# Will this change to a Trainium2 kernel pass its check?

The kernel runs 3 model parts in a row (pythia, phi, minicpm) on the 8 cores of one Trainium2 chip. It is written with Tile and Bass and kept as a source tree under src/, which a build step joins into one file. The check builds it, runs it in the instruction-level simulator with the race detector on, and compares the outputs with a reference. The source before the change passes.

## The change

~~~diff
--- a/src/common/exchange.py
+++ b/src/common/exchange.py
@@ -83,22 +83,11 @@
                     pieces = flow.pieces + sum(len(to(0)) for of, to in sends if of is flow)
                     self.cc.wait_inc(flow.slot, pieces * arm.arrivals(), acquire=buffers)
             if last:
-                told = self.told + sum(len(to(0)) for _, to in sends) + (getattr(self, "probed", 0) if arm.rank == 4 else 0)
+                told = self.told + sum(len(to(0)) for _, to in sends)
                 self._settle(told * arm.engines(arm.rank, 0) if arm.rank else 0)
         for flow, pieces in sends:
             flow.pieces += len(pieces(0))
             self.told += len(pieces(0))
-    def probe(self, k, flow, there, here, junk, who=4):
-        self.sources += [here]
-        for arm in arms(self.tc, ENG.Pool):
-            if arm.rank == who:
-                self._send(flow, there[0:1, 0:1], here, arm, 0)
-            elif arm.rank == 0:
-                self.cc.wait_inc(flow.slot, arm.engines(who, 0), acquire=[there])
-        for arm in arms(self.tc, ENG.DVE):
-            if arm.rank == 0:
-                k.dve.tensor_copy(out=junk, in_=there)
-        self.probed = getattr(self, "probed", 0) + 1
     def all_to_root(self, flow, pieces, masks, arrived):
         self.sources += [here for _, here in pieces(0)]
         union = 0
--- a/src/minicpm/attention.py
+++ b/src/minicpm/attention.py
@@ -4,7 +4,7 @@
 from src.common.softmax import exponentials, negated_max_of, row_max, total_and_inverse
 from src.minicpm import loads
 from src.minicpm.cache import (
-    new_context, new_exponential, new_latent, new_latent_columns, new_latent_norm, new_scores, rot_evacuations,
+    new_context, new_exponential, new_latent, new_latent_columns, new_latent_norm, new_scores,
 )
 from src.minicpm.config import B, C, DOWN_EARLY, H, HL, ROW, SCALE
 def receive_queries(k, warm):
@@ -84,7 +84,6 @@
     new_latent(k)
     rope_scores(k, 0)
     new_latent_norm(k)
-    rot_evacuations(k, 1, "aa")
     for g in range(4):
         scores(k, 0, g)
         maximum(k, 0, g)
@@ -102,9 +101,10 @@
         maximum(k, 1, g)
     negated_max(k, 1)
 def att2(k):
-    for groups, engines in (((0, 1), "aa"), ((2, 3), "vv")):
+    for n, (groups, engines) in enumerate((((0, 1), "aa"), ((2, 3), "vv"))):
         weight_transposes(k, 0, groups)
         weight_evacuations(k, 0, groups, engines)
+        k.wait(f"weights{n}")
         for s in range(2):
             context(k, 0, s, groups)
         if groups[0] == 0:
@@ -118,6 +118,7 @@
     weight_transposes(k, 1, (0, 1))
     weight_evacuations(k, 1, (0, 1), "vv")
     normalize_context(k, 0)
+    k.wait("weights2")
     context(k, 1, 0, (0, 1))
     weight_transposes(k, 1, (2,))
     weight_evacuations(k, 1, (2,), "va")
--- a/src/minicpm/cache.py
+++ b/src/minicpm/cache.py
@@ -1,5 +1,5 @@
 from src.common import pipeline
-from src.common.base import ALU, AX, CORES, F32, P
+from src.common.base import ACT, ALU, AX, CORES, F32, P
 from src.common.norm import inverse_rms
 from src.common.pe import turn
 from src.common.softmax import exponentials
@@ -58,8 +58,8 @@
         k.dve.tensor_reduce(k.ssq[:, pair : pair + 1], _new_rows(k, pair)[:, C + ROT :], AX.X, ALU.add)
     inverse_rms(k, k.rst[:], k.ssq[:], C, EPS, by_exp=True)
     for pair in range(2):
-        latent, factor = _new_rows(k, pair)[:, 0:C], k.rst[:, pair : pair + 1]
-        k.dve.scalar_tensor_tensor(k.nlat[:, pair, 0:C], latent, factor, k.gcb[:], ALU.mult, ALU.mult)
+        k.act.activation(k.nraw[:, pair], _new_rows(k, pair)[:, 0:C], ACT.Copy, scale=k.rst[:, pair : pair + 1])
+        k.mul("p", k.nlat[:, pair, 0:C], k.nraw[:, pair], k.gcb[:])
         k.copy("a", k.nlat[:, pair, C:], _new_rows(k, pair)[:, C : C + ROT])
 def new_latent_columns(k):
     columns = k.whole("columns")[:, 384:396]
--- a/src/minicpm/config.py
+++ b/src/minicpm/config.py
@@ -30,7 +30,8 @@
 ROW_SIN = ROW_COS + 32
 ROW_END = ROW_SIN + 32
 WARM = {
-    "queries": 5, "before the mix": 3, "mix": 2, "x2": 8, "activation": 3, "shares": 6,
+    "queries": 4, "weights0": 2, "weights1": 1, "weights2": 1, "before the mix": 5, "mix": 2, "x2": 8, "activation": 3,
+    "shares": 6,
 }
 SHARDS = shards(
     columns=("w_q", "w_kv", "w_o", "w_gate", "w_up"), rows=("w_down",),
--- a/src/minicpm/front.py
+++ b/src/minicpm/front.py
@@ -94,9 +94,10 @@
     absorb_w_uk(k)
     send_queries(k)
 def keys(k):
-    left = rot_evacuations(k, 0, "va")
+    left = rot_evacuations(k, 0, "aa")
     k.stream.run("minicpm_main", loads.gate_up(k, range(GATED[1], len(GATE_UP))), left, row=GATE_ROW)
     rot_transposes(k, 1)
     early_latents(k, range(BL))
+    rot_evacuations(k, 1, "aa")
     new_latent_rows(k)
 
--- a/src/minicpm/plan.py
+++ b/src/minicpm/plan.py
@@ -60,6 +60,7 @@
     "dexp": held([B, CORES * KV + 2 * KV], "keys att0"),
     "ssq": held([P, 2], "att0", F32),
     "rst": held([P, 2], "att0", F32),
+    "nraw": held([P, 2, C], "att0", F32),
     "nlat": held([P, 2, C + ROT], "att0 att2"),
     "ncol": held([P, 2, 6], "att0"),
     "snew": held([P, 2], "att0 att2", F32),
@@ -96,7 +97,8 @@
 BANKS = {
     "whole": (0, 1, 2, 3, 4, 5, 6, 7),
     "wait": {
-        "queries": 0, "before the mix": 5, "mix": 2, "x2": 0, "activation": 2, "shares": 0,
+        "queries": 0, "weights0": 2, "weights1": 1, "weights2": 4, "before the mix": 5, "mix": 2, "x2": 0,
+        "activation": 2, "shares": 0,
     },
     "rows": 0,
     "w_uk": (4, 5),
--- a/src/pythia/down.py
+++ b/src/pythia/down.py
@@ -1,5 +1,5 @@
 from src.common import pipeline
-from src.common.base import CORES, F32, OWN, P, PARTS, chunk_columns
+from src.common.base import CORES, OWN, P, PARTS, chunk_columns
 from src.common.exchange import GatheredRows, Rows, hand_on
 from src.common.partials import pull
 from src.common.pe import accumulate
@@ -59,8 +59,6 @@
         done[hands.full, full + len(chunks)] = [k.wo[2], k.wdn[len(DOWN) - 1], k.mixT, k.mixR, *k.hid]
         done[hands.free, len(chunks)].append(part)
 def tell(k, i):
-    if i < 3:
-        k.xch.probe(k, k.xch.flow(), k.probe[i][:], k.part[i % 2][0:1, 0, 4, 0:2].bitcast(F32), k.pjunk[:])
     k.told[i] = k.xch.flow()
     k.xch.tell(k.told[i], k.part[i % 2][:])
 def mine(k, i):
@@ -83,8 +81,8 @@
     return k.rows_of[i].store(k.xch, k.sp, k.out[i * P : (i + 1) * P, :])
 def down(k):
     k.rows_of = [*(Rows(x[:]) for x in k.heir.x), *(GatheredRows(k, k.own, n) for n in range(NT - HANDED))]
-    shared = [mine(k, i) for i in range(NT)] + [rows.whole for rows in k.rows_of] + [t[:] for t in k.probe]
-    k.xch.open(shared, 3 * NT + 3, own_barrier=True)
+    shared = [mine(k, i) for i in range(NT)] + [rows.whole for rows in k.rows_of]
+    k.xch.open(shared, 3 * NT, own_barrier=True)
     project(k, 0)
     bias_sum(k, k.bias[:], k.bias16[:])
     k.told = {}
--- a/src/pythia/plan.py
+++ b/src/pythia/plan.py
@@ -42,8 +42,6 @@
     **{f"part{n}": held([P, CORES, PARTS, OW], "down end") for n in range(2)},
     **{f"mine{i}": held([P, OWN], "down end") for i in range(HANDED)},
     **{f"own{n}": held([P, OWN], "down end") for n in range(NT - HANDED)},
-    **{f"probe{n}": held([1, 1], "down end", F32) for n in range(3)},
-    "pjunk": held([1, 1], "down end", F32),
     "bias16": held([P, 2, OWN], "rest down"),
     "bias": held([P, OWN], "down end", F32),
     "xcols": held([P, NT, OWN], "rest end"),
~~~

## Review

The diff removes probe() from src/common/exchange.py and its probe calls, its count 3 * NT + 3 and its tiles from src/pythia/down.py and src/pythia/plan.py; it also adds nraw and three WARM points. Which lines of src/ still name probe, nraw, nlat, rot_evacuations, WARM or k.wait, and who opens, tells and settles?

~~~text
$ grep -rnE 'probe|pjunk|nraw|nlat|rot_evacuations|WARM|\.wait\(|def wait|\.told|_settle|xch\.open|"wait"' src
src/pythia/down.py:63:        k.xch.probe(k, k.xch.flow(), k.probe[i][:], k.part[i % 2][0:1, 0, 4, 0:2].bitcast(F32), k.pjunk[:])
src/pythia/down.py:64:    k.told[i] = k.xch.flow()
src/pythia/down.py:65:    k.xch.tell(k.told[i], k.part[i % 2][:])
src/pythia/down.py:70:    k.xch.hear(k.told[i])
src/pythia/down.py:86:    shared = [mine(k, i) for i in range(NT)] + [rows.whole for rows in k.rows_of] + [t[:] for t in k.probe]
src/pythia/down.py:87:    k.xch.open(shared, 3 * NT + 3, own_barrier=True)
src/pythia/down.py:90:    k.told = {}
src/pythia/config.py:26:WARM = {"statistics": 24, "more statistics": 10, "second gains": 1}
src/pythia/layer.py:12:    TILES, BANKS, SHARDS, WARM = plan.TILES, plan.BANKS, config.SHARDS, config.WARM
src/pythia/plan.py:45:    **{f"probe{n}": held([1, 1], "down end", F32) for n in range(3)},
src/pythia/plan.py:46:    "pjunk": held([1, 1], "down end", F32),
src/common/layer.py:28:        return [self.mm(out, zeros(self, P), moving, start=True) for _ in range(self.WARM[wait])]
src/common/exchange.py:23:        self.triggers, self.sources, self.told, self.counted = [], [], 0, 0
src/common/exchange.py:86:                told = self.told + sum(len(to(0)) for _, to in sends) + (getattr(self, "probed", 0) if arm.rank == 4 else 0)
src/common/exchange.py:87:                self._settle(told * arm.engines(arm.rank, 0) if arm.rank else 0)
src/common/exchange.py:90:            self.told += len(pieces(0))
src/common/exchange.py:91:    def probe(self, k, flow, there, here, junk, who=4):
src/common/exchange.py:101:        self.probed = getattr(self, "probed", 0) + 1
src/common/exchange.py:119:            self._settle((self.told * arm.engines(arm.rank, 0) if arm.rank else 0) + union.bit_count())
src/common/exchange.py:121:        assert not self.told
src/common/exchange.py:125:    def _settle(self, told):
src/phi/config.py:30:WARM = {}
src/phi/layer.py:65:    k.xch.open(arrivals, TT + 2 + TT + TT + k.heir.FLOWS, counted=2, pulled=[t[:] for t in k.partial])
src/phi/layer.py:73:    TILES, BANKS, SHARDS, WARM = plan.TILES, plan.BANKS, config.SHARDS, config.WARM
src/minicpm/mix.py:59:    k.wait("before the mix")
src/minicpm/mix.py:61:    k.wait("mix")
src/minicpm/mix.py:69:    waiting = k.wait("x2")
src/minicpm/config.py:32:WARM = {
src/minicpm/layer.py:27:    TILES, BANKS, SHARDS, WARM = plan.TILES, plan.BANKS, config.SHARDS, config.WARM
src/minicpm/layer.py:58:    def wait(self, name, moving=None):
src/minicpm/layer.py:59:        return self.idle(self.whole("wait", name), name, moving)
src/minicpm/front.py:6:from src.minicpm.cache import early_latents, new_latent_rows, rot_evacuations, rot_transposes
src/minicpm/front.py:97:    left = rot_evacuations(k, 0, "va")
src/minicpm/plan.py:63:    "nlat": held([P, 2, C + ROT], "att0 att2"),
src/minicpm/plan.py:98:    "wait": {
src/minicpm/attention.py:7:    new_context, new_exponential, new_latent, new_latent_columns, new_latent_norm, new_scores, rot_evacuations,
src/minicpm/attention.py:83:    receive_queries(k, k.wait("queries", k.qe[:].rearrange("p n i m -> p (n i m)")))
src/minicpm/attention.py:87:    rot_evacuations(k, 1, "aa")
src/minicpm/ffn.py:86:    k.wait("activation")
src/minicpm/ffn.py:90:    k.wait("shares")
(45 lines in all)
~~~

The grep showed probe used in src/pythia/down.py and src/common/exchange.py, and k.wait leading to BANKS "wait" in src/minicpm/plan.py. Hazards: warm banks 2, 1 and 4 over live PSUM tiles, and SBUF placement of nraw. What banks and lives do the tiles and banks of src/minicpm/plan.py give?

~~~text
$ cat -n src/minicpm/plan.py | sed -n '48,127p'
48	    "rab": held([B, HQ], "ready project", F32),
49	    "rat": held([HQ, B], "project", F32),
50	    "wukt": held([HE, HL, 2, P], "ready project"),
51	    "qpart": held([P, QW], "project"),
52	    "qt": held([HQ, HL * B], "project"),
53	    "qsend": held([B, HL * ROW], "project ffn"),
54	    "kvsend": held([B, KV], "project ffn"),
55	    "qrecv": held([B, HL * ROW], "meet att0"),
56	    "kvrecv": held([B, KV], "meet keys"),
57	    "nrow": held([B, KV], "keys", F32),
58	    "nturn": held([B, ROT], "keys", F32),
59	    "nsq": held([B, KV], "keys", F32),
60	    "dexp": held([B, CORES * KV + 2 * KV], "keys att0"),
61	    "ssq": held([P, 2], "att0", F32),
62	    "rst": held([P, 2], "att0", F32),
63	    "nlat": held([P, 2, C + ROT], "att0 att2"),
64	    "ncol": held([P, 2, 6], "att0"),
65	    "snew": held([P, 2], "att0 att2", F32),
66	    "qe": held([P, 2, BL, 64], "ready att2"),
67	    "qr": held([P, BL, 64], "ready att2"),
68	    **{f"kt{i}": held([P, ST, P, 2], f"keys att{i // 2}") for i in range(BL)},
69	    "rott": held([P, BL * 4, P], "keys att1"),
70	    "pm": held([P, 8, P, 2], "att1 att2"),
71	    **{f"ptw{i}": held([P, 2, 8, H, 2], "att2") for i in range(2)},
72	    **{f"mx{i}": held([P, 4], "att0 att2", F32) for i in range(2)},
73	    **{f"m4{i}": held([P, 1], "att0 att2", F32) for i in range(2)},
74	    **{f"nb{i}": held([P, 1], "att0 att2", F32) for i in range(2)},
75	    **{f"sums{i}": held([P, 5], "att0 att2", F32) for i in range(2)},
76	    **{f"total{i}": held([P, 1], "att0 att2", F32) for i in range(2)},
77	    **{f"rs{i}": held([P, 1], "att0 att2", F32) for i in range(2)},
78	    **{f"rsb{i}": held([P, 2, H], "att0 att2", F32) for i in range(2)},
79	    **{f"dg{i}": held([P, 2, H], "att0 att2") for i in range(2)},
80	    "ctxt": held([P, 2, BL, H], "att0 values"),
81	    "mixrow": held([P, 640], "values ffn"),
82	    "mixt": held([P, 5, 4, B], "mix"),
83	    "part": held([P, NL], "mix ffn"),
84	    "x2s": held([B, KD, B], "mix ffn"),
85	    "h2t": held([P, KD, B], "ffn"),
86	    "sq2": held([P, KD, B], "ffn"),
87	    "sqs": held([P, B], "ffn"),
88	    "r2": held([P, 1], "ffn", F32),
89	    "gz": held([P, 224], "values ffn", F32),
90	    "hid": held([P, 224], "ffn"),
91	    "hidt": held([P, KT_F // 2, B], "ffn", F32),
92	    "hidr": held([REM, B], "ffn"),
93	    "psend": held([P, CORES, NB], "ffn"),
94	    "fin": held([P, NB], "ffn"),
95	}
96	BANKS = {
97	    "whole": (0, 1, 2, 3, 4, 5, 6, 7),
98	    "wait": {
99	        "queries": 0, "before the mix": 5, "mix": 2, "x2": 0, "activation": 2, "shares": 0,
100	    },
101	    "rows": 0,
102	    "w_uk": (4, 5),
103	    "rms": 7,
104	    "new": 3,
105	    "queries": (0, 4),
106	    "turned": 1,
107	    "absorbed": (6, 1),
108	    "rope": 2,
109	    "keys": (0, 5),
110	    "staging": (((4, 3), (6, 1)), ((7, 2), (4, 3)), ((6, 1), (7, 2)), ((4, 3), (6, 1))),
111	    "position": (7, 4),
112	    "columns": 7,
113	    "received": (2, 6, 0),
114	    "scores": ((0, 1, 2, 3), (4, 5, 6, 7)),
115	    "weights": {(0, 0): (0, 1), (0, 2): (2, 3), (1, 0): (1, 3), (1, 2): (4, 5), (1, 3): (1, 3)},
116	    "context": (0, 2),
117	    "reciprocals": (2, 6),
118	    "heads": (0, 1, 2),
119	    "mix": (7, 0, 1, 3, 4),
120	    "w_o": (2, 6),
121	    "x2": (3, 4),
122	    "gate_up": 5,
123	    "squares": 7,
124	    "down": (2, 7, 0),
125	    "out": 6,
126	}
~~~

The diff places the three new waits in att2 of src/minicpm/attention.py. Which banks do the scores, transposes and contexts hold?

~~~text
$ cat -n src/minicpm/attention.py | sed -n '8,87p'
8	)
9	from src.minicpm.config import B, C, DOWN_EARLY, H, HL, ROW, SCALE
10	def receive_queries(k, warm):
11	    regions = [k.whole16("received", n)[:, 0 : HL * B] for n in range(3)]
12	    rope, *lat = [region.rearrange("p (h r i) -> p h r i", h=HL, r=CORES) for region in regions]
13	    flat = lambda out: out.rearrange("p r i -> p (r i)")
14	    pairs = [
15	        (flat(rope[rows, h]), k.qrecv[:, ROW * h + C : ROW * h + ROW]) for rows in GROUPS for h in range(HL)
16	    ]
17	    pairs += [
18	        (flat(lat[n][:, h]), k.qrecv[:, ROW * h + P * n : ROW * h + P * n + P]) for n in range(2) for h in range(HL)
19	    ]
20	    turn(k, pairs, k.ident[0:B, 0:B])
21	    for letter, dst, src in (("a", k.qr[:], rope), ("v", k.qe[:, 0], lat[0]), ("a", k.qe[:, 1], lat[1])):
22	        dst = dst[:, :, 0:H].rearrange("p i (h r) -> p i h r", r=CORES)
23	        inst = k.copy(letter, dst, src.rearrange("p h r i -> p i h r"))
24	        free_of(k.tc, inst, warm, "PE runs it ahead of the transposes copied here")
25	def scores_bank(k, pair, g):
26	    return k.whole("scores", [pair, g])
27	def rope_scores(k, pair):
28	    for s in range(2):
29	        i = 2 * pair + s
30	        for g in ((1, 2, 3, 0), (0, 1, 2, 3))[pair]:
31	            rows = GROUPS[g]
32	            keys = k.rott[rows, 4 * i : 4 * i + 4, :].rearrange("p n s -> p (n s)")
33	            k.mm(scores_bank(k, pair, g)[64 * s : 64 * s + 64, :], k.qr[rows, i, :], keys, start=True)
34	def scores(k, pair, g):
35	    for n in range(2):
36	        for s in range(2):
37	            i = 2 * pair + s
38	            k.mm(scores_bank(k, pair, g)[64 * s : 64 * s + 64, :], k.qe[:, n, i, :], k.kt[i][:, g::4, :, n])
39	def maximum(k, pair, g):
40	    row_max(k, k.mx[pair][:, g : g + 1], scores_bank(k, pair, g))
41	def negated_max(k, pair):
42	    negated_max_of(k, k.nb[pair][:], k.mx[pair][:], k.snew[:, pair : pair + 1], SCALE, k.m4[pair][:])
43	def pair_exponentials(k, pair, g):
44	    src = scores_bank(k, pair, g).rearrange("q (b u p) -> q b p u", b=2, u=2)
45	    exponentials(k, k.pm[:, 2 * g : 2 * g + 2], src, k.nb[pair][:], SCALE, sums=k.sums[pair][:, g : g + 1])
46	def softmax_sums(k, pair):
47	    k.dve.tensor_scalar(k.dg[pair][:], k.idp[:], k.sums[pair][:, 4:5], None, ALU.mult)
48	    total_and_inverse(k, k.total[pair][:], k.rs[pair][:], k.sums[pair][:])
49	def weight_bank(k, pair, groups, s):
50	    return k.whole("weights", [(pair, groups[0]), s])
51	def weight_transposes(k, pair, groups):
52	    for g in groups:
53	        for b in (2 * g, 2 * g + 1):
54	            for s in range(2):
55	                rows, col = slice(64 * s, 64 * s + H), H * (b - 2 * groups[0])
56	                words = k.pm[rows, b].rearrange("q p u -> q (p u)").bitcast(F32)
57	                k.tr(weight_bank(k, pair, groups, s)[:, col : col + H], words, k.identf[rows, rows])
58	def weight_evacuations(k, pair, groups, engines):
59	    first, n = 2 * groups[0], 2 * len(groups)
60	    for s in range(2):
61	        dst = k.ptw[pair][:, s, first : first + n].rearrange("p b m u -> p (b m u)").bitcast(F32)
62	        k.copy(engines[s], dst, weight_bank(k, pair, groups, s)[:, 0 : n * H])
63	def context_bank(k, pair):
64	    return k.whole("context", pair)[:, 0 : 4 * H].rearrange("c (k s m) -> c k s m", k=2, s=2)
65	def context(k, pair, s, groups):
66	    ptw, i, out = k.ptw[pair], 2 * pair + s, context_bank(k, pair)
67	    for g in groups:
68	        for b in (2 * g, 2 * g + 1):
69	            for u in range(2):
70	                t = 4 * (2 * (b % 2) + u) + g
71	                for n in range(2):
72	                    start = (s, b, u, n) == (0, 0, 0, 0)
73	                    k.mm(out[:, n, s, :], k.lat[i][:, t, n::2], ptw[:, s, b, :, u], start=start)
74	def spread_reciprocals(k, pair):
75	    out = k.whole("reciprocals", pair)[:, 0:P]
76	    k.tr(out, k.rs[pair][:].to_broadcast([P, P]), k.identf[:])
77	    k.copy("v", k.rsb[pair][:], out.rearrange("c (s m) -> c s m", s=2)[:, :, 0:H])
78	def normalize_context(k, pair):
79	    for n in range(2):
80	        out = k.ctxt[:, n, 2 * pair : 2 * pair + 2, :]
81	        k.mul("v", out, context_bank(k, pair)[:, n], k.rsb[pair][:])
82	def att0(k):
83	    receive_queries(k, k.wait("queries", k.qe[:].rearrange("p n i m -> p (n i m)")))
84	    new_latent(k)
85	    rope_scores(k, 0)
86	    new_latent_norm(k)
87	    rot_evacuations(k, 1, "aa")
~~~

The lines gave scores pair 0 banks 0 to 3, scores pair 1 banks 4 to 7, weights (0, 0) 0 and 1, (0, 2) 2 and 3, (1, 0) 1 and 3, contexts 0 and 2; the warm banks are 2, 1 and 4. In which order do exponentials, transposes and contexts run around the new waits?

~~~text
$ cat -n src/minicpm/attention.py | sed -n '82,142p'
82	def att0(k):
83	    receive_queries(k, k.wait("queries", k.qe[:].rearrange("p n i m -> p (n i m)")))
84	    new_latent(k)
85	    rope_scores(k, 0)
86	    new_latent_norm(k)
87	    rot_evacuations(k, 1, "aa")
88	    for g in range(4):
89	        scores(k, 0, g)
90	        maximum(k, 0, g)
91	        if g == 1:
92	            new_latent_columns(k)
93	    new_scores(k)
94	    negated_max(k, 0)
95	def att1(k):
96	    k.stream.run("minicpm_down_early", loads.w_down(k, range(DOWN_EARLY)))
97	    for g in range(4):
98	        pair_exponentials(k, 0, g)
99	    rope_scores(k, 1)
100	    for g in range(4):
101	        scores(k, 1, g)
102	        maximum(k, 1, g)
103	    negated_max(k, 1)
104	def att2(k):
105	    for groups, engines in (((0, 1), "aa"), ((2, 3), "vv")):
106	        weight_transposes(k, 0, groups)
107	        weight_evacuations(k, 0, groups, engines)
108	        for s in range(2):
109	            context(k, 0, s, groups)
110	        if groups[0] == 0:
111	            new_exponential(k, 0)
112	    softmax_sums(k, 0)
113	    for g in range(4):
114	        pair_exponentials(k, 1, g)
115	    new_exponential(k, 1)
116	    new_context(k, 0)
117	    spread_reciprocals(k, 0)
118	    weight_transposes(k, 1, (0, 1))
119	    weight_evacuations(k, 1, (0, 1), "vv")
120	    normalize_context(k, 0)
121	    context(k, 1, 0, (0, 1))
122	    weight_transposes(k, 1, (2,))
123	    weight_evacuations(k, 1, (2,), "va")
124	    context(k, 1, 1, (0, 1))
125	    weight_transposes(k, 1, (3,))
126	    weight_evacuations(k, 1, (3,), "va")
127	    softmax_sums(k, 1)
128	    context(k, 1, 0, (2,))
129	    context(k, 1, 1, (2,))
130	    spread_reciprocals(k, 1)
131	    context(k, 1, 0, (3,))
132	    context(k, 1, 1, (3,))
133	    new_context(k, 1)
134	    normalize_context(k, 1)
~~~

The two listings of attention.py held k.pm, k.snew and new_latent calls. The diff's nraw is written in cache.py, and the moved rot_evacuations call lives in front.py. Which banks and tiles do rot_transposes, rot_evacuations and new_latent_rows use, and on which engines?

~~~text
$ cat -n src/minicpm/cache.py | sed -n '1,80p'
1	from src.common import pipeline
2	from src.common.base import ALU, AX, CORES, F32, P
3	from src.common.norm import inverse_rms
4	from src.common.pe import turn
5	from src.common.softmax import exponentials
6	from src.minicpm.config import B, C, EPS, H, KV, ROT, SCALE
7	def rot_transposes(k, pair):
8	    slots = lambda n: k.rot[pair][:, 4 * n : 4 * n + 4, :].rearrange("p t r -> p (t r)")
9	    turn(k, [(k.whole16("keys", pair)[:, P * n : P * n + P], slots(n)) for n in range(8)])
10	def rot_evacuations(k, pair, engines):
11	    src = k.whole16("keys", pair).rearrange("p (u n i s) -> p u i n s", u=2, n=4, i=2)
12	    dst = k.rott[:, 8 * pair : 8 * pair + 8, :].rearrange("p (i n) (s u) -> p u i n s", i=2, u=2)
13	    return [k.copy(engines[u], dst[:, u], src[:, u]) for u in range(2)][-1]
14	def _half(half):
15	    return [4 * n + 2 * half + j for n in range(4) for j in range(2)]
16	def lat_transposes(k, i, half):
17	    for n, t in enumerate(_half(half)):
18	        words = k.lat[i][:, t, :].bitcast(F32)
19	        for g in range(2):
20	            rows, out = slice(64 * g, 64 * g + 64), k.whole("staging", [i, half, g])
21	            last = k.tr(out[:, 64 * n : 64 * n + 64], words[rows, :], k.identf[rows, rows])
22	    return last
23	def lat_evacuation(k, i, half, g, letter):
24	    words = k.kt[i][:].rearrange("w t p k -> w t (p k)").bitcast(F32)
25	    dst = words.rearrange("w (n h j) p -> w h n j p", h=2, j=2)[:, half]
26	    src = k.whole("staging", [i, half, g]).rearrange("w (n j s) -> w n j s", j=2, s=64)
27	    return k.copy(letter, dst[:, :, :, 64 * g : 64 * g + 64], src)
28	def early_latents(k, sequences):
29	    halves = [(i, half) for i in sequences for half in range(2)]
30	    def step(i, half):
31	        fill = lambda: lat_transposes(k, i, half)
32	        drain = lambda g, letter: lat_evacuation(k, i, half, g, letter)
33	        banks = [k.banks[n] for n in k.bank_number("staging", [i, half])] if (i, half) in halves[-3:] else []
34	        return fill, drain, banks + ([k.kt[i]] if half else [])
35	    whole = [*(k.lat[i] for i in sequences), k.identf]
36	    pipeline.run_halves(k, "early_latents", [step(*half) for half in halves], 3, whole)
37	def new_latent_rows(k):
38	    raw, rope, spread = k.kvrecv, KV - ROT, [B, CORES, KV]
39	    out, squares = k.dexp[:, 0 : CORES * KV].rearrange("q (r j) -> q r j", r=CORES), k.dexp[:, CORES * KV :]
40	    k.mul("p", k.nrow[:], raw[:], k.cm[:])
41	    k.mul("p", k.nturn[:, 0:16], raw[:, rope + 16 : KV], k.sm[:, 0:16])
42	    k.mul("p", k.nturn[:, 16:32], raw[:, rope : rope + 16], k.sm[:, 16:32])
43	    k.add("p", k.nrow[:, rope:], k.nrow[:, rope:], k.nturn[:])
44	    ranks = k.ranks[:].unsqueeze(2).to_broadcast(spread)
45	    k.mul("p", out, k.nrow[:].unsqueeze(1).to_broadcast(spread), ranks)
46	    k.mul("p", k.nsq[:], raw[:], k.lm[:])
47	    k.mul("p", k.nsq[:], k.nsq[:], raw[:])
48	    k.copy("p", squares[:, 0:KV], k.nsq[:])
49	    k.pool.tensor_tensor(out=squares[:, KV:], in0=k.nsq[:], in1=squares[:, 0:KV], op=ALU.subtract)
50	def _new_rows(k, pair):
51	    return k.whole("position", pair)[:, 0 : C + ROT + 2 * KV]
52	def new_latent(k):
53	    for pair in range(2):
54	        sel = k.sel[:, 2 * pair : 2 * pair + 2, :].rearrange("q s m -> q (s m)")
55	        k.mm(_new_rows(k, pair), sel, k.dexp[:], start=True)
56	def new_latent_norm(k):
57	    for pair in range(2):
58	        k.dve.tensor_reduce(k.ssq[:, pair : pair + 1], _new_rows(k, pair)[:, C + ROT :], AX.X, ALU.add)
59	    inverse_rms(k, k.rst[:], k.ssq[:], C, EPS, by_exp=True)
60	    for pair in range(2):
61	        latent, factor = _new_rows(k, pair)[:, 0:C], k.rst[:, pair : pair + 1]
62	        k.dve.scalar_tensor_tensor(k.nlat[:, pair, 0:C], latent, factor, k.gcb[:], ALU.mult, ALU.mult)
63	        k.copy("a", k.nlat[:, pair, C:], _new_rows(k, pair)[:, C : C + ROT])
64	def new_latent_columns(k):
65	    columns = k.whole("columns")[:, 384:396]
66	    for pair in range(2):
67	        for n, cols in enumerate((slice(0, C, 2), slice(1, C, 2), slice(C + ROT - P, C + ROT))):
68	            out = columns[:, 6 * pair + 2 * n : 6 * pair + 2 * n + 2]
69	            k.mm(out, k.nlat[:, pair, cols], k.ident[:, 0:P:64], start=pair == 0 and n == 0)
70	    k.copy("a", k.ncol[:].rearrange("p a b -> p (a b)"), columns)
71	def new_scores(k):
72	    out = k.whole("columns")
73	    for s in range(2):
74	        rows = slice(64 * s, 64 * s + 64)
75	        for pair in range(2):
76	            for n in range(2):
77	                col = k.ncol[:, pair, 2 * n + s : 2 * n + s + 1]
78	                k.mm(out[rows, pair : pair + 1], k.qe[:, n, 2 * pair + s, :], col, start=pair == 0 and n == 0)
79	    for s in range(2):
80	        rows = slice(64 * s, 64 * s + 64)
~~~

The first grep listed probe and tell in src/pythia/down.py between lines 63 and 87; in the diff, rank 0's wait_inc in probe acquires the probe tile, which its DVE then copies. In what order do the probe, the pulls and the reuse of part0 and part1 stand?

~~~text
$ cat -n src/pythia/down.py | sed -n '36,112p'
36	    i, done, full, hands = first // PARTS, {}, 0, k.hands
37	    tokens, part = slice(i * P, (i + 1) * P), k.part[i % 2]
38	    def products(features, weights, start=False, stop=False):
39	        return [k.pe.matmul(acc[:], features, chunk_columns(weights, c), start=start, stop=stop) for acc, c in chunks]
40	    with k.tc.tile_critical(name="down_last", done=done):
41	        steps = [(k.mixT[:, j, tokens], k.wo[j][:]) for j in range(2)]
42	        steps += [(k.hid[f][:, tokens], DOWN.of(k.wdn, f)) for f in range(NF)]
43	        free = {0: k.wo[0], 1: k.wo[1]} | {b + 1: k.wdn[n] for n, (_, b) in enumerate(DOWN.cuts)}
44	        for n, (features, weights) in enumerate(steps[:-1]):
45	            *_, last = products(features, weights, start=n == 0)
46	            if n in free:
47	                last.then_inc(hands.full, 1)
48	                full += 1
49	                done[hands.full, full] = [free[n]]
50	        for rank in pe_arms(k.nc):
51	            if owns_rest(rank, i):
52	                products(k.mixR[:, tokens], k.wo[2][:])
53	        for inst in products(*steps[-1], stop=True):
54	            inst.then_inc(hands.full, 1)
55	        for n, (acc, c) in enumerate(chunks):
56	            k.act.wait_ge(hands.full, full + n + 1)
57	            k.copy("a", part[:, :, c, :], acc[:]).then_inc(hands.free, 1)
58	            done[hands.free, n + 1] = [acc]
59	        done[hands.full, full + len(chunks)] = [k.wo[2], k.wdn[len(DOWN) - 1], k.mixT, k.mixR, *k.hid]
60	        done[hands.free, len(chunks)].append(part)
61	def tell(k, i):
62	    if i < 3:
63	        k.xch.probe(k, k.xch.flow(), k.probe[i][:], k.part[i % 2][0:1, 0, 4, 0:2].bitcast(F32), k.pjunk[:])
64	    k.told[i] = k.xch.flow()
65	    k.xch.tell(k.told[i], k.part[i % 2][:])
66	def mine(k, i):
67	    return k.mine[i][:] if i < HANDED else k.rows_of[i].mine
68	def sum_tile(k, i):
69	    out, letter = mine(k, i), "v" if i < HANDED else "p"
70	    k.xch.hear(k.told[i])
71	    pull(k, k.xch.flow(), out, k.part[i % 2])
72	    k.add(letter, k.work[:], out, k.bias[:])
73	    k.add(letter, out, k.work[:], k.xcols[:, i])
74	def leave(k, i, **last):
75	    rows, flow = k.rows_of[i], k.xch.flow()
76	    if i < HANDED:
77	        hand_on(k, flow, rows.whole, mine(k, i))
78	        store(k, i)
79	    else:
80	        rows.keep(k.pool)
81	        k.xch.to_root([(flow, rows.pieces(0, OWN))], [(flow, [rows.whole])], **last)
82	def store(k, i):
83	    return k.rows_of[i].store(k.xch, k.sp, k.out[i * P : (i + 1) * P, :])
84	def down(k):
85	    k.rows_of = [*(Rows(x[:]) for x in k.heir.x), *(GatheredRows(k, k.own, n) for n in range(NT - HANDED))]
86	    shared = [mine(k, i) for i in range(NT)] + [rows.whole for rows in k.rows_of] + [t[:] for t in k.probe]
87	    k.xch.open(shared, 3 * NT + 3, own_barrier=True)
88	    project(k, 0)
89	    bias_sum(k, k.bias[:], k.bias16[:])
90	    k.told = {}
91	    tell(k, 0)
92	    sum_tile(k, 0)
93	    leave(k, 0)
94	    tell(k, 1)
95	def second(k):
96	    sum_tile(k, 1)
97	    leave(k, 1)
98	def third(k):
99	    project(k, 1)
100	    tell(k, 2)
101	def fifth(k):
102	    project_last(k)
103	    tell(k, 3)
104	def sixth(k):
105	    sum_tile(k, 2)
106	    leave(k, 2)
107	def end(k):
108	    sum_tile(k, 3)
109	    leave(k, 3, last=True)
110	    k.xch.close()
111	def store_last(k):
112	    for i in (2, 3):
~~~

The first grep put told, _settle and the probe in src/common/exchange.py. What do open, tell, hear and _settle count, and which increments reach each slot once the probe is gone?

~~~text
$ cat -n src/common/exchange.py | sed -n '14,93p'
14	    def open(self, shared, flows, counted=1, own_barrier=False, pulled=()):
15	        self.collective = self.tc.collective(
16	            replica_groups=GROUPS, shared_outs=shared, shared_ins=pulled, sems=flows + counted,
17	            alternate_barrier_sems=own_barrier,
18	        )
19	        self.cc = self.collective.__enter__()
20	        self.slots = list(self.cc.sems)
21	        self.spare = [self.slots.pop() for _ in range(counted)]
22	        self.sent = self.spare.pop() if counted else None
23	        self.triggers, self.sources, self.told, self.counted = [], [], 0, 0
24	    def close(self):
25	        assert not self.slots, "flows of the block that nothing uses"
26	        for view in self.sources:
27	            self.arena.check_view(view)
28	        self.collective.__exit__(None, None, None)
29	    @contextmanager
30	    def block(self, shared, flows, **kind):
31	        self.open(shared, flows, **kind)
32	        yield self
33	        self.close()
34	    def flow(self):
35	        return Flow(self.slots.pop(0))
36	    def _broadcast(self, flow, there, here, **word):
37	        flow.broadcast += self.cc.remote_dma_broadcast_einops(
38	            there, here, remote_sem=flow.slot, local_sem=self.sent, **word
39	        )
40	        self.triggers.append(self.cc.last_trigger)
41	        self.sources.append(here)
42	        self.counted += 1
43	    def scatter(self, flow, there, here, word, **sizes):
44	        self._broadcast(flow, there, here, rearrange=word, sizes=sizes)
45	    def gather(self, flow, there, here, word, **sizes):
46	        self._broadcast(flow, there, here, repeat=word, sizes=sizes)
47	    def arrive(self, flow, *buffers, pool=False):
48	        self.cc.wait_inc(flow.slot, flow.broadcast, acquire=list(buffers), block_collective=pool)
49	    def tell(self, flow, here):
50	        flow.broadcast = self.cc.remote_sem_update_broadcast(flow.slot, release_for_reading=[here]).ins.remote_sem_inc()
51	    def hear(self, flow):
52	        self.cc.wait_inc(flow.slot, flow.broadcast, block_collective=True)
53	    def pull(self, flow, there, here, word):
54	        read = self.cc.remote_dma_broadcast_einops(there, here, remote_sem=flow.slot, reduce=word, op=ALU.add)
55	        self.cc.wait_inc(flow.slot, read, acquire_for_writing=[here])
56	    def reader(self, inst):
57	        return free_of(self.tc, inst, self.triggers, "the arrivals cover the data")
58	    def _send(self, flow, there, here, arm, target, counted=True):
59	        self.cc.remote_dma(
60	            there, here, remote_sem=flow.slot, local_sem=self.sent if counted else None, pid=arm.chip[target].pnc,
61	            routing_id=arm.chip[target].rid, dma_engine_mask=arm.mask(arm.rank, target),
62	        )
63	    def swap(self, flow, there, here, shared):
64	        for arm in arms(self.tc, ENG.Pool):
65	            other = arm.rank ^ 1
66	            self._send(flow, there(arm.rank), here(arm.rank), arm, other)
67	            self.cc.wait_inc(flow.slot, arm.engines(other, arm.rank), acquire=[shared])
68	    def give(self, flow, there, here, gives):
69	        for arm in arms(self.tc, ENG.Pool):
70	            other = arm.rank ^ 1
71	            if gives(arm.rank):
72	                self._send(flow, there, here, arm, other, counted=False)
73	            else:
74	                self.cc.wait_inc(flow.slot, arm.engines(other, arm.rank), acquire=[there])
75	    def to_root(self, sends, arrived=(), last=False):
76	        self.sources += [here for _, pieces in sends for _, here in pieces(0)]
77	        for arm in arms(self.tc, ENG.Pool):
78	            for flow, pieces in sends if arm.rank else ():
79	                for there, here in pieces(arm.rank):
80	                    self._send(flow, there, here, arm, 0)
81	            if arm.rank == 0:
82	                for flow, buffers in arrived:
83	                    pieces = flow.pieces + sum(len(to(0)) for of, to in sends if of is flow)
84	                    self.cc.wait_inc(flow.slot, pieces * arm.arrivals(), acquire=buffers)
85	            if last:
86	                told = self.told + sum(len(to(0)) for _, to in sends) + (getattr(self, "probed", 0) if arm.rank == 4 else 0)
87	                self._settle(told * arm.engines(arm.rank, 0) if arm.rank else 0)
88	        for flow, pieces in sends:
89	            flow.pieces += len(pieces(0))
90	            self.told += len(pieces(0))
91	    def probe(self, k, flow, there, here, junk, who=4):
92	        self.sources += [here]
93	        for arm in arms(self.tc, ENG.Pool):
~~~

The lines answered the order: exponentials of pair 0 (att1) precede bank 2's warm products, weight (0, 0) evacuations precede bank 1's, exponentials of pair 1 precede bank 4's; likely no value is lost. From grep line 28 of src/common/layer.py: what do the idle products read and write?

~~~text
$ cat -n src/common/layer.py | sed -n '1,75p'
1	from src.common.arena import Scope
2	from src.common.base import ACT, ALU, F32, P
3	from src.common.constants import zeros
4	from src.common.exchange import Exchange
5	from src.common.pipeline import Handshake
6	from src.common.stream import Stream
7	class Core:
8	    def __init__(self, tc, arena):
9	        self.tc, self.nc, self.arena = tc, tc.nc, arena
10	        self.stream, self.xch, self.hands = Stream(tc), Exchange(tc, arena), Handshake(tc)
11	        self.shared = Scope(arena, "shared")
12	class Layer(Scope):
13	    def __init__(self, core, ins, out):
14	        super().__init__(core.arena, self.NAME, core.shared)
15	        self.tc, self.nc, self.ins, self.out = core.tc, core.nc, ins, out
16	        self.stream, self.xch, self.hands = core.stream, core.xch, core.hands
17	        nc = core.nc
18	        self.pe, self.act, self.dve, self.pool, self.sp = nc.tensor, nc.scalar, nc.vector, nc.gpsimd, nc.sync
19	        self.start()
20	    def start(self):
21	        pass
22	    def mm(self, out, weights, moving, start=False, stop=True):
23	        return self.pe.matmul(out, weights, moving, start=start, stop=stop, skip_group_check=True)
24	    def tr(self, out, in_, ident=None):
25	        return self.pe.transpose(out, in_, self.ident[:] if ident is None else ident)
26	    def idle(self, out, wait, moving=None):
27	        moving = zeros(self, out.shape[-1]) if moving is None else moving
28	        return [self.mm(out, zeros(self, P), moving, start=True) for _ in range(self.WARM[wait])]
29	    def engine(self, letter):
30	        return {"v": self.dve, "a": self.act, "p": self.pool}[letter]
31	    def copy(self, letter, out, in_):
32	        engine = self.engine(letter)
33	        return (engine.copy if letter == "a" else engine.tensor_copy)(out=out, in_=in_)
34	    def copy_words(self, letter, out, in_):
35	        return self.copy(letter, out.bitcast(F32), in_.bitcast(F32))
36	    def add(self, letter, out, in0, in1):
37	        return self.engine(letter).tensor_tensor(out=out, in0=in0, in1=in1, op=ALU.add)
38	    def mul(self, letter, out, in0, in1):
39	        return self.engine(letter).tensor_tensor(out=out, in0=in0, in1=in1, op=ALU.mult)
40	    def affine(self, letter, out, in_, gain, bias=None):
41	        if letter == "a":
42	            if bias is None:
43	                return self.act.mul(out, in_, gain)
44	            return self.act.activation(out=out, in_=in_, func=ACT.Identity, scale=gain, bias=bias)
45	        add = {} if bias is None else {"op1": ALU.add}
46	        return self.engine(letter).tensor_scalar(out=out, in0=in_, scalar1=gain, scalar2=bias, op0=ALU.mult, **add)
47	    def gelu(self, out, in_, bias):
48	        return self.act.activation(out=out, in_=in_, func=ACT.Gelu_apprx_tanh, bias=bias, scale=1.0)
~~~

In src/pythia/down.py tell releases part[i % 2] and hear precedes pull; flows without probes are 4 tells, 4 pulls, 4 leaves if NT is 4. Where are pull, hand_on, project, the steps down to end, NT and HANDED set, and who holds arena space?

~~~text
$ grep -rnE 'def (pull|hand_on|project|project_last|held|arms|free_of|mul|copy|run)\b|(down|second|third|fourth|fifth|sixth|end)\(k\)|^(NT|HANDED|HL|C|ROT|KV|P)\b.*=|ACT\.Copy|gcb|"rot|STAGES|STEPS|class Arena|order=|att0' src
src/main.py:22:    "phi.sum1 minicpm.att0",
src/pythia/down.py:20:def project(k, section):
src/pythia/down.py:32:def project_last(k):
src/pythia/down.py:84:def down(k):
src/pythia/down.py:95:def second(k):
src/pythia/down.py:98:def third(k):
src/pythia/down.py:101:def fifth(k):
src/pythia/down.py:104:def sixth(k):
src/pythia/down.py:107:def end(k):
src/pythia/config.py:4:NT = T // P
src/pythia/config.py:7:ROT = 10
src/pythia/config.py:23:HANDED = 2
src/pythia/layer.py:13:    STAGES = {"head": head, "two": pass_two, "up": up, "rest": rest, "down": down, "second": second, "third": third}
src/pythia/layer.py:14:    STAGES |= {"fifth": fifth, "sixth": sixth, "end": end, "store_last": store_last}
src/pythia/layer.py:16:        for name in ("triples", "mv", "rstd", "xn", "qkv", "rot", "qk", "probs", "turned", "av", "up"):
src/pythia/plan.py:24:    "rot": held([P, 2 * HC, 2 * ROT], "two up", F32, bufs=2),
src/pythia/plan.py:55:    "rotary": 2,
src/pythia/qkv.py:6:    ps = k.bank("rotary", [P, ROT, 2 * NT])
src/pythia/qkv.py:20:        k.rot_of[i], k.qk_of[i] = k.new("rot"), k.new("qk")
src/common/partials.py:3:def pull(k, flow, own, partial):
src/common/base.py:8:P = 128
src/common/layer.py:31:    def copy(self, letter, out, in_):
src/common/layer.py:38:    def mul(self, letter, out, in0, in1):
src/common/arena.py:22:def held(shape, life, dtype=BF16, bufs=1, follows=None):
src/common/arena.py:42:class Arena:
src/common/stream.py:20:    def run(self, name, loads, after=None, row=None):
src/common/order.py:5:def free_of(tc, inst, others, reason):
src/common/routes.py:15:def arms(tc, *engines):
src/common/exchange.py:53:    def pull(self, flow, there, here, word):
src/common/exchange.py:143:def hand_on(k, flow, x, mine, pool=False):
src/common/program.py:15:    def run(self):
src/common/program.py:21:                by_name[owner].STAGES[name](by_name[owner])
src/common/program.py:27:def run(tc, layers, timeline, ins, outs):
src/common/pipeline.py:5:def run(k, name, steps, depth, whole=()):
src/phi/config.py:6:HL = HEADS // CORES
src/phi/config.py:8:ROT = 16
src/phi/layer.py:74:    STAGES = {"fetch": fetch, "hand": hand, "stats0": stats0, "turn0": turn0, "stats1": stats1, "turn1": turn1}
src/phi/layer.py:75:    STAGES |= {"totals": totals}
src/phi/layer.py:76:    STAGES |= {"qkv0": qkv0, "qkv1": qkv1, "up": up, "open": open_block, "up_more": up_more}
src/phi/layer.py:77:    STAGES |= {"down0": down0, "out0": out0, "down1": down1, "down1_end": down1_end}
(83 lines in all)
~~~

Idle writes the whole named bank with start=True and zero weights. The grep put held and Arena in src/common/arena.py lines 22 and 42. How does that arena place nraw over its life?

~~~text
$ cat -n src/common/arena.py | sed -n '1,80p'
1	from itertools import count, takewhile
2	from typing import NamedTuple
3	from src.common.base import BF16, F32, P
4	from src.common.packing import pack
5	SBUF_BYTES = 207 * 1024
6	BANK_BYTES = 2048
7	ALIGN = 32
8	WIDTH = {BF16: 2, F32: 4}
9	class Held(NamedTuple):
10	    shape: tuple
11	    first: str
12	    last: str
13	    dtype: object
14	    bufs: int
15	    follows: str | None
16	    @property
17	    def bytes(self):
18	        n = WIDTH[self.dtype]
19	        for width in self.shape[1:]:
20	            n *= width
21	        return -(-n // ALIGN) * ALIGN * self.bufs
22	def held(shape, life, dtype=BF16, bufs=1, follows=None):
23	    stages = life.split()
24	    return Held(tuple(shape), stages[0], stages[-1], dtype, bufs, follows)
25	def followers(plans):
26	    tiles = ((owner, name, tile) for owner, (tiles, _) in plans.items() for name, tile in tiles.items())
27	    return {(owner, name): tuple(tile.follows.split(".")) for owner, name, tile in tiles if tile.follows}
28	def lives(plans, timeline):
29	    steps = {stage: n for n, stages in enumerate(timeline) for stage in stages.split()}
30	    staged = {stage.split(".")[0] for stage in steps}
31	    out = {}
32	    for owner, (tiles, _) in plans.items():
33	        for name, tile in tiles.items():
34	            ends = (0, len(timeline))
35	            if owner in staged:
36	                ends = steps[f"{owner}.{tile.first}"], steps[f"{owner}.{tile.last}"]
37	            assert ends[0] <= ends[1], f"{owner}.{name} ends before it begins"
38	            out[owner, name] = (tile.bytes, *ends)
39	    return out
40	def every_second(plans):
41	    return [*plans][2::2]
42	class Arena:
43	    def __init__(self, ctx, tc, plans, timeline):
44	        self.plans, self.timeline, self.step, self.keys = plans, timeline, 0, {}
45	        self.lives = lives(plans, timeline)
46	        self.at = pack(self.lives, SBUF_BYTES, followers(plans), every_second(plans))
47	        self.sbuf = ctx.enter_context(tc.sbuf_pool(name="arena", bufs=1))
48	        self.psum = ctx.enter_context(tc.psum_pool(name="banks", bufs=1))
49	    def check(self, owner, name):
50	        _, first, last = self.lives[owner, name]
51	        assert first <= self.step <= last, f"{owner}.{name} is used in '{self.timeline[self.step]}', outside its life"
52	    def check_view(self, view):
53	        self.check(*self.keys[view.tensor.name])
54	    def tile(self, owner, name):
55	        held, label = self.plans[owner][0][name], f"{owner}_{name}"
56	        at = self.at[owner, name]
57	        tile = self.sbuf.tile(list(held.shape), held.dtype, name=label, tag=label, bufs=held.bufs, offset=at)
58	        self.keys[tile[:].tensor.name] = owner, name
59	        return tile
60	    def finish(self):
61	        unused = set(self.lives) - set(self.keys.values())
62	        assert not unused, f"tiles that nothing names: {sorted(unused)}"
63	    def bank_number(self, owner, purpose, at):
64	        n = self.plans[owner][1][purpose]
65	        for key in at if isinstance(at, list) else [] if at is None else [at]:
66	            n = n[key]
67	        return n
68	    def bank(self, owner, purpose, at, shape, dtype):
69	        n = self.bank_number(owner, purpose, at)
70	        return self.psum.tile(shape, dtype, name=f"{owner}_{purpose}_b{n}", offset=n * BANK_BYTES)
71	class Series:
72	    def __init__(self, scope, name, n):
73	        self.scope, self.name, self.n = scope, name, n
74	    def __len__(self):
75	        return self.n
76	    def __getitem__(self, i):
77	        if not 0 <= i < self.n:
78	            raise IndexError(f"{self.name}{i}")
79	        return getattr(self.scope, f"{self.name}{i}")
80	class Scope:
~~~

The grep showed that src/main.py line 22 puts phi.sum1 beside minicpm.att0. In which order do the stages of src/pythia, src/phi and src/minicpm stand?

~~~text
$ cat -n src/main.py | sed -n '1,50p'
1	from src.common.program import run, shards_of
2	from src.minicpm.layer import MiniCPM
3	from src.phi.layer import Phi
4	from src.pythia.layer import Pythia
5	LAYERS = (Pythia, Phi, MiniCPM)
6	TIMELINE = (
7	    "pythia.head",
8	    "pythia.two",
9	    "pythia.up",
10	    "pythia.rest phi.fetch",
11	    "phi.hand pythia.down",
12	    "phi.stats0 pythia.second",
13	    "pythia.third phi.turn0 phi.stats1",
14	    "phi.totals pythia.sixth pythia.fifth",
15	    "phi.turn1 phi.qkv0 minicpm.meet",
16	    "phi.qkv1 pythia.end",
17	    "phi.up minicpm.early phi.open phi.up_more",
18	    "minicpm.fetch minicpm.hand pythia.store_last phi.down0",
19	    "minicpm.more minicpm.ready phi.down1 phi.out0 phi.sum0 minicpm.arrived minicpm.squares minicpm.start minicpm.rms phi.down1_end",
20	    "minicpm.gate minicpm.project",
21	    "minicpm.keys phi.end0",
22	    "phi.sum1 minicpm.att0",
23	    "minicpm.att1 phi.end1",
24	    "minicpm.att2",
25	    "minicpm.values minicpm.mix minicpm.x2 phi.store0 phi.store1",
26	    "minicpm.ffn minicpm.output phi.closed",
27	)
28	def input_shard_spec():
29	    return shards_of(LAYERS)
30	def tile_stack_pythia_phi_minicpm_b_kernel(tc, ins, outs):
31	    run(tc, LAYERS, TIMELINE, ins, outs)
~~~

Pull in src/common/exchange.py calls wait_inc on its flow with acquire_for_writing=[here], and tell broadcasts with release_for_reading. How does the library treat release_for_reading, block_collective and the alternate barrier semaphores?

~~~text
$ grep -rnE 'release_for_reading|block_collective|alternate_barrier_sems' lib/concourse
(library or docs, not printed)
~~~

How the library releases the part tiles across cores was not read; main.py puts att0 at step 15, counting from 0. The question for the check is whether the open points, the packing of nraw, the part tiles' reuse and Copy with a tensor scale, hold.

## Verdict

1. The change removes three probes, moves rot_evacuations(k, 1) to keys, splits the latent product through nraw, and adds three idle groups. 2. Banks: weights0 writes bank 2, whose pair 0 scores pair_exponentials read in att1 (attention.py 97-98). weights1 writes bank 1 after weight_evacuations of (0, 0) (banks 0, 1); the context stays in bank 0. weights2 writes bank 4 after the pair 1 exponentials (113-114); weights (1, 0) use 1 and 3, contexts 0 and 2. No value shown is lost; the PSUM tiles' waits are likely placed by Tile. The banks of new_exponential and new_context were not all read. 3. rott is held from keys to att1 (plan.py 69), and keys pair 1 is bank 5, outside the staging banks (plan.py 109-110), so the earlier evacuation reads the same words. 4. nraw is written and read in new_latent_norm within att0; arena.py packs it by life. Its fit in 207 * 1024 bytes is open, as is Copy with a tensor scale. 5. Each probe took one flow and one counted send of rank 4; the flows 3 * NT + 3, the term probed in told, the tiles and the calls go together, so the remaining counts agree. 6. The heaviest open risk is a data race on part0 and part1: tell, hear and pull remain, and each probe was a send of rank 4 to a tile that rank 0 acquires and copies. The library's release was not read. It likely holds, so the kernel likely passes.

Forecast: passes.

## The check

~~~text
tile_stack_pythia_phi_minicpm_b.py: 48 modules, 2719 lines
Relative error of output 0 in the simulator: 4.075e-03
Relative error of output 1 in the simulator: 5.973e-03
Relative error of output 2 in the simulator: 7.531e-03
1 passed
~~~

## What the pass rests on

The check passed with relative errors 4.075e-03, 5.973e-03 and 7.531e-03, so the open points held in this run. The idle groups rest on their bank numbers. How does whole make the tile of a bank: one tensor per bank, or a new one for each call?

~~~text
$ grep -rnE 'whole\(self|whole16\(self|whole =|_whole|self\.banks|def bank|\.banks\b' src
src/common/arena.py:63:    def bank_number(self, owner, purpose, at):
src/common/arena.py:68:    def bank(self, owner, purpose, at, shape, dtype):
src/common/arena.py:100:    def bank(self, purpose, shape, dtype=F32, at=None):
src/common/arena.py:102:    def bank_number(self, purpose, at=None):
src/common/exchange.py:137:        self.whole = whole
src/phi/out.py:18:    acc, rows = k.heir.banks[k.bank_number("x_sum")][0:n, 0:NL], P // CORES
src/minicpm/layer.py:35:        self.banks = [self.bank("whole", [P, BANK], at=n) for n in range(8)]
src/minicpm/layer.py:36:        self.banks16 = [b[:].bitcast(BF16) for b in self.banks]
src/minicpm/layer.py:54:    def whole(self, purpose, at=None):
src/minicpm/layer.py:55:        return self.banks[self.bank_number(purpose, at)][:]
src/minicpm/layer.py:56:    def whole16(self, purpose, at=None):
src/minicpm/layer.py:57:        return self.banks16[self.bank_number(purpose, at)]
src/minicpm/cache.py:33:        banks = [k.banks[n] for n in k.bank_number("staging", [i, half])] if (i, half) in halves[-3:] else []
src/minicpm/cache.py:35:    whole = [*(k.lat[i] for i in sequences), k.identf]
~~~

Since Scope begins at line 80 of src/common/arena.py, where the earlier lines stopped: how do tiles and banks of a scope come to be, and are they made anew or kept?

~~~text
$ cat -n src/common/arena.py | sed -n '80,130p'
80	class Scope:
81	    def __init__(self, arena, owner, outer=None):
82	        self._arena, self._owner, self._outer, self._placed = arena, owner, outer, {}
83	    def __getattr__(self, name):
84	        if name.startswith("_"):
85	            raise AttributeError(name)
86	        tiles = self._arena.plans[self._owner][0]
87	        if name in tiles:
88	            self._arena.check(self._owner, name)
89	            if name not in self._placed:
90	                self._placed[name] = self._arena.tile(self._owner, name)
91	            return self._placed[name]
92	        if f"{name}0" in tiles:
93	            return Series(self, name, sum(1 for _ in takewhile(lambda i: f"{name}{i}" in tiles, count())))
94	        if self._outer is None:
95	            raise AttributeError(f"{self._owner} has no {name}")
96	        return getattr(self._outer, name)
97	    def new(self, name):
98	        self._arena.check(self._owner, name)
99	        return self._arena.tile(self._owner, name)
100	    def bank(self, purpose, shape, dtype=F32, at=None):
101	        return self._arena.bank(self._owner, purpose, at, shape, dtype)
102	    def bank_number(self, purpose, at=None):
103	        return self._arena.bank_number(self._owner, purpose, at)
104	    def scratch(self, purpose, cols, at=None):
105	        return self.bank(purpose, [P, cols], at=at)[:]
~~~

The grep put wait at line 58 of src/minicpm/layer.py. How do whole and wait in that file choose the PSUM tensor for the idle products?

~~~text
$ cat -n src/minicpm/layer.py | sed -n '24,75p'
24	    k.stream.run("minicpm_gate1", gate_up(k, range(before_x, to)), k.x_there)
25	class MiniCPM(Layer):
26	    NAME = "minicpm"
27	    TILES, BANKS, SHARDS, WARM = plan.TILES, plan.BANKS, config.SHARDS, config.WARM
28	    FLOWS = config.FLOWS
29	    STAGES = {"meet": lambda k: None, "early": early, "fetch": fetch, "hand": hand, "more": second_cache, "gate": gate}
30	    STAGES |= {"ready": ready, "arrived": x_arrived, "start": begin}
31	    STAGES |= {"squares": squares_of_x, "rms": rms_of_x, "project": project, "keys": keys}
32	    STAGES |= {"att0": att0, "att1": att1, "att2": att2, "values": values, "mix": mix, "x2": await_x2, "ffn": ffn}
33	    STAGES |= {"output": output}
34	    def start(self):
35	        self.banks = [self.bank("whole", [P, BANK], at=n) for n in range(8)]
36	        self.banks16 = [b[:].bitcast(BF16) for b in self.banks]
37	    def arrivals(self):
38	        return self.kvrecv, self.qrecv, self.inbox
39	    @property
40	    def x(self):
41	        return self.inbox[0:B, 0:D]
42	    @property
43	    def mrecv(self):
44	        return self.inbox[:, 0:640]
45	    @property
46	    def x2t(self):
47	        return self.inbox[:, 640 : 640 + KD * B].rearrange("p (t b) -> p t b", b=B)
48	    @property
49	    def precv(self):
50	        return self.inbox[:, D:].rearrange("p (s n) -> p s n", s=CORES)
51	    @property
52	    def orow(self):
53	        return self.x
54	    def whole(self, purpose, at=None):
55	        return self.banks[self.bank_number(purpose, at)][:]
56	    def whole16(self, purpose, at=None):
57	        return self.banks16[self.bank_number(purpose, at)]
58	    def wait(self, name, moving=None):
59	        return self.idle(self.whole("wait", name), name, moving)
~~~

Lines 34 to 36 and 54 to 59 of src/minicpm/layer.py answered: start makes one tensor per bank, whole returns a view of it, and wait passes that view to idle and returns its matmuls. An idle group is therefore a plain later write to that tensor. The patch moves weights1 to bank 0. Does any guard refuse it, or are values lost silently?

Bank 1 for weights1 is a choice that no wait replaces. At that point bank 0 holds the context of pair 0: context(k, 0, s, (0, 1)) has accumulated there and groups (2, 3) are to be added. One tensor covers each bank, so the idle product is one more write to the tensor that holds them. On bank 0, its zeros with start=True erase the partial sums of groups 0 and 1, and normalize_context reads only the rest. No tensor name changes and no order is missing, so output 2 should be wrong.

~~~diff
--- a/src/minicpm/plan.py
+++ b/src/minicpm/plan.py
@@ -97,7 +97,7 @@
 BANKS = {
     "whole": (0, 1, 2, 3, 4, 5, 6, 7),
     "wait": {
-        "queries": 0, "weights0": 2, "weights1": 1, "weights2": 4, "before the mix": 5, "mix": 2, "x2": 0,
+        "queries": 0, "weights0": 2, "weights1": 0, "weights2": 4, "before the mix": 5, "mix": 2, "x2": 0,
         "activation": 2, "shares": 0,
     },
     "rows": 0,
~~~

Wrong values: the build and the race detector should accept the patch, outputs 0 and 1 should keep their errors, and output 2 likely exceeds its tolerance because half of the cached context of pair 0 is erased.

~~~text
tile_stack_pythia_phi_minicpm_b.py: 48 modules, 2719 lines
Relative error of output 0 in the simulator: 4.075e-03
Relative error of output 1 in the simulator: 5.973e-03
Relative error of output 2 in the simulator: 6.384e-02
E   AssertionError: relative error 6.383555e-02 > 2e-2 in output 2
E   assert 0.06383554671975554 < 0.02
1 failed
~~~

## Why

In src/minicpm/layer.py each bank is one tensor, and idle in src/common/layer.py writes zeros over the whole bank with start=True. The change puts weights1 in bank 1, whose pair 0 weights weight_evacuations has already copied to ptw0, while the unfinished context of pair 0 stays in bank 0. This version passed, output 2 at 7.531e-03. With only weights1 moved to bank 0, between the context products of groups (0, 1) and (2, 3), output 2 failed at 6.384e-02 against 2e-2; outputs 0 and 1 kept their errors. No run isolates the removed probes, nraw, the moved rot_evacuations(k, 1) or the other idle groups. In these runs the weights1 idle product passed over a bank whose values had been read, and failed over a half-built sum.

Read before the verdict: src/minicpm/plan.py:48-127, src/minicpm/attention.py:8-87, src/minicpm/attention.py:82-142, src/minicpm/cache.py:1-80, src/pythia/down.py:36-112, src/common/exchange.py:14-93, src/common/layer.py:1-75, src/common/arena.py:1-80, src/main.py:1-50.
